# Will this change to a Trainium2 kernel pass its check?

The kernel runs 3 model parts in a row (glmedge, zamba, falcon3) on the 8 cores of one Trainium2 chip. It is written with Tile and Bass and kept as a source tree under src/, which a build step joins into one file. The check builds it, runs it in the instruction-level simulator with the race detector on, and compares the outputs with a reference. The source before the change passes.

## The change

~~~diff
--- a/src/falcon3/attend.py
+++ b/src/falcon3/attend.py
@@ -5,7 +5,7 @@
     t, s = k.t, k.s
     k.pe.wait_ge(s.const_pool, consts.QM)
     k.pe.wait_ge(s.kt_dve, 8)
-    k.pe.wait_ge(s.fx_dve, 13)
+    k.pe.wait_ge(s.fx_dve, 10)
     for i in range(4):
         for c in range(2):
             for n in range(4):
@@ -15,29 +15,29 @@
     t, s, ps = k.t, k.s, k.bank[1][:, 0:257]
     stat = [t.fstat[:, i:i + 1] for i in range(4)]
     k.dve.wait_ge(s.fx_pe, 3)
-    softmax.shift(k, ps, stat, plan.SCALE, s.fx_dve, 13)
-    k.act.wait_ge(s.fx_dve, 15)
+    softmax.shift(k, ps, stat, plan.SCALE, s.fx_dve, 10)
+    k.act.wait_ge(s.fx_dve, 12)
     softmax.exponent(k, t.fp[:, 0:257], ps, stat[1], stat[2], plan.SCALE).then_inc(s.fx_act, 1)
-    k.dve.wait_ge(s.fx_act, 8)
-    softmax.divide(k, [(t.fp[:, 0:257], stat[3])], stat, s.fx_dve, 15)
+    k.dve.wait_ge(s.fx_act, 5)
+    softmax.divide(k, [(t.fp[:, 0:257], stat[3])], stat, s.fx_dve, 12)
 def turn(k):
     t, s = k.t, k.s
     half, row = k.bank[1].bitcast(BF16), k.bank[1][:, 128:256]
-    k.pe.wait_ge(s.fx_dve, 17)
+    k.pe.wait_ge(s.fx_dve, 14)
     for h in range(2):
         k.pe.transpose(half[:, h * 128:(h + 1) * 128], t.fp[:, h * 128:(h + 1) * 128], t.ident[:])
     k.pe.matmul(row, t.fp[:, 256:257].to_broadcast([128, 128]), t.ident[:], start=True, stop=True).then_inc(s.fx_pe, 1)
     k.dve.wait_ge(s.fx_pe, 4)
     k.dve.tensor_copy(t.fpT[:].rearrange("p h n j -> p (h n j)"), half[:, 0:256]).then_inc(s.fx_dve, 1)
     k.dve.tensor_copy(t.fpb[:].rearrange("p n j -> p (n j)"), row).then_inc(s.fx_dve, 1)
-    k.dve.wait_ge(s.fx_dve, 19)
+    k.dve.wait_ge(s.fx_dve, 16)
     wide = [128, 4, 4, 2]
     for c in range(2):
         k.dve.tensor_tensor(out=t.fnew[:, c], in0=t.fa[:, 6 + c, :].rearrange("p (n i) -> p n i", n=4).unsqueeze(3).to_broadcast(wide),
                             in1=t.fpb[:, :, 0:8].rearrange("p n (i g) -> p n i g", g=2), op=OP.mult).then_inc(s.fx_dve, 1)
 def mix(k):
     t, s, ps = k.t, k.s, k.bank[1]
-    k.pe.wait_ge(s.fx_dve, 19)
+    k.pe.wait_ge(s.fx_dve, 16)
     for i in range(2):
         k.pe.wait_ge(s.full[plan.V[i]], plan.FULL_V[i])
     for c in range(2):
@@ -47,7 +47,7 @@
                 last = k.pe.matmul(ps[:, 32 * c + 2 * b:32 * c + 2 * b + 2], cache[:, h, c * 128:(c + 1) * 128], t.fpT[:, h, b // 4, i:i + 2], start=h == 0, stop=h == 1)
     last.then_inc(s.fx_pe, 1)
     k.dve.wait_ge(s.fx_pe, 5)
-    k.dve.wait_ge(s.fx_dve, 21)
+    k.dve.wait_ge(s.fx_dve, 18)
     flat = lambda a: a.rearrange("p c n i g -> p (c n i g)")
     k.dve.tensor_tensor(out=t.fmT[:].rearrange("p c b g -> p (c b g)"), in0=flat(t.fnew[:]), in1=ps[:, 0:64], op=OP.add).then_inc(s.fx_dve, 1)
 
--- a/src/falcon3/final.py
+++ b/src/falcon3/final.py
@@ -6,10 +6,10 @@
     k.dve.wait_ge(s.fin_here, 16)
     for i in range(2):
         k.dve.tensor_tensor(out=t.fsum[:, i, :], in0=two(t.fin[:, 4 * i:4 * i + 2, :]), in1=two(t.fin[:, 4 * i + 2:4 * i + 4, :]), op=OP.add).then_inc(s.fx_dve, 1)
-    k.dve.wait_ge(s.fx_dve, 25)
+    k.dve.wait_ge(s.fx_dve, 22)
     a, b = (t.fsum[:, i, :].rearrange("p (h n i) -> p n h i", h=2, n=16) for i in range(2))
     k.dve.tensor_tensor(out=t.fy[:], in0=a, in1=b, op=OP.add).then_inc(s.fx_dve, 1)
-    k.pe.wait_ge(s.fx_dve, 26)
+    k.pe.wait_ge(s.fx_dve, 23)
     k.pe.wait_ge(s.z_dve, 3)
     k.pe.wait_ge(s.fd_act, 12)
     for j, bank in enumerate(BANKS):
--- a/src/falcon3/oproj.py
+++ b/src/falcon3/oproj.py
@@ -3,7 +3,7 @@
 from src.falcon3 import plan
 def project(k):
     t, s, ps = k.t, k.s, k.bank[1]
-    k.pe.wait_ge(s.fx_dve, 22)
+    k.pe.wait_ge(s.fx_dve, 19)
     for i in range(2):
         k.pe.wait_ge(s.full[plan.O[i]], plan.FULL_O[i])
     for n in range(16):
@@ -13,6 +13,6 @@
     k.dve.wait_ge(s.fx_pe, 6)
     four = lambda a: a.rearrange("p (r m i) -> p r m i", r=8, m=2)
     k.dve.scalar_tensor_tensor(out=four(t.part[:]), in0=t.xr[:, :, 64:96].rearrange("p r (m i) -> p r m i", m=2), scalar=0.25, in1=four(ps[:, 0:256]), op0=OP.mult, op1=OP.add).then_inc(s.fx_dve, 1)
-    k.pool.wait_ge(s.fx_dve, 23)
+    k.pool.wait_ge(s.fx_dve, 20)
     exchange.to_all(k, t.fin[:], t.part[:], s.fin_here, s.sent)
 
--- a/src/falcon3/plan.py
+++ b/src/falcon3/plan.py
@@ -5,7 +5,7 @@
     ("kT", "keys", 0, [128, 16, 2, 258], BF16), ("qm", "keys", 16512, [128, 2, 4, 136], BF16), ("yo", "keys", 0, [32, 2048], BF16),
     ("m_x3", "message", 16000, [128, 8, 96], BF16), ("xr", "message", 14464, [128, 8, 96], BF16),
     ("fin", "weights", S4, [128, 8, 256], BF16),
-    ("sx", "weights", S5, [128, 2, 32], BF16), ("fsq", "weights", S5 + 128, [128, 2, 32], BF16), ("fss", "weights", S5 + 256, [128, 16], F32),
+    ("sx", "weights", S5, [128, 2, 2, 16], BF16), ("rx", "weights", S5 + 3776, [128, 2, 2, 16], BF16), ("fsq", "weights", S5 + 128, [128, 2, 32], BF16), ("fss", "weights", S5 + 256, [128, 16], F32),
     ("frs", "weights", S5 + 320, [128, 16], F32), ("fa", "weights", S5 + 384, [128, 8, 16], F32), ("ft", "weights", S5 + 896, [128, 2, 3, 16], F32),
     ("fp", "weights", S5 + 1280, [128, 258], BF16), ("fpT", "weights", S5 + 1824, [128, 2, 4, 32], BF16), ("fpb", "weights", S5 + 2336, [128, 4, 32], F32),
     ("fnew", "weights", S5 + 2848, [128, 2, 4, 4, 2], F32), ("fmT", "weights", S5 + 3104, [128, 2, 16, 2], BF16), ("fstat", "weights", S5 + 3232, [128, 4], F32),
--- a/src/falcon3/qkv.py
+++ b/src/falcon3/qkv.py
@@ -6,10 +6,10 @@
     t, s = k.t, k.s
     k.dve.wait_ge(s.x3_here, 16)
     k.dve.tensor_reduce(out=t.fss[:], in_=t.xr[:, :, 32:64].bitcast(F32).rearrange("p r i -> p i r"), axis=AX.X, op=OP.add).then_inc(s.fx_dve, 1)
-    k.act.wait_ge(s.fx_dve, 6)
+    k.act.wait_ge(s.fx_dve, 3)
     k.act.preload_act_table_set(norm.TABLE)
     k.act.activation(t.frs[:], t.fss[:], AF.Ln, bias=t.eps6[:], scale=1.0 / 2048).then_inc(s.fx_act, 1)
-    k.act.wait_ge(s.fx_act, 6)
+    k.act.wait_ge(s.fx_act, 3)
     k.act.activation(t.frs[:], t.frs[:], AF.Exp, scale=-0.5).then_inc(s.fx_act, 1)
 def _weights(k, name, c0, c):
     if name == "q":
@@ -33,13 +33,13 @@
     cos, sin = (t.vec[:, c:c + 1] for c in (vectors.COS, vectors.SIN))
     step = lambda i: i.then_inc(s.fx_dve, 1)
     k.dve.wait_ge(s.fx_pe, 2)
-    k.dve.wait_ge(s.fx_act, 7)
+    k.dve.wait_ge(s.fx_act, 4)
     step(k.dve.tensor_tensor(out=t.fa[:], in0=k.bank[1][:, 0:128].rearrange("p (n i) -> p n i", n=8), in1=t.frs[:].unsqueeze(1).to_broadcast([128, 8, 16]), op=OP.mult))
-    k.dve.wait_ge(s.fx_dve, 7)
+    k.dve.wait_ge(s.fx_dve, 4)
     lo, hi = t.fa[:, 0:3, :], t.fa[:, 3:6, :]
     step(k.dve.tensor_scalar(out=t.ft[:, 0], in0=hi, scalar1=sin, scalar2=None, op0=OP.mult))
     step(k.dve.tensor_scalar(out=t.ft[:, 1], in0=lo, scalar1=sin, scalar2=None, op0=OP.mult))
-    k.dve.wait_ge(s.fx_dve, 9)
+    k.dve.wait_ge(s.fx_dve, 6)
     k.dve.wait_ge(s.kt_act, 8)
     for c, (x, op) in enumerate(((lo, OP.subtract), (hi, OP.add))):
         q = t.qm[:, c].rearrange("p n (b s) -> p s (n b)", s=34)[:, 0:2, :]
--- a/src/falcon3/tokens.py
+++ b/src/falcon3/tokens.py
@@ -3,11 +3,12 @@
 def emit(k):
     t, s, ps = k.t, k.s, k.bank[5][:, 448:480]
     tok = t.x3[:, :, 0:64].rearrange("p m (i two) -> p m i two", two=2)[:, :, :, 1]
+    halves = lambda a: a.rearrange("p m (h i) -> p m h i", h=2)
+    by_half = lambda a: a.rearrange("p h m i -> p m h i")
     gain = t.vec[:, vectors.FA:vectors.FA + 2].unsqueeze(2).to_broadcast([128, 2, 32])
-    halves = lambda a: a.rearrange("p m (h i) -> p h m i", h=2)
     k.dve.wait_ge(s.z_pe, 3)
     k.dve.wait_ge(s.x3_dve, 2)
-    k.dve.tensor_tensor(out=t.sx[:], in0=tok, in1=gain, op=OP.mult).then_inc(s.fx_dve, 1)
+    k.dve.tensor_tensor(out=by_half(t.sx[:]), in0=halves(tok), in1=halves(gain), op=OP.mult).then_inc(s.fx_dve, 1)
     k.act.wait_ge(s.z_pe, 3)
     k.act.wait_ge(s.x3_dve, 2)
     k.act.activation(t.fsq[:], tok, AF.Square).then_inc(s.fx_act, 1)
@@ -16,16 +17,19 @@
     for m in range(2):
         last = k.pe.matmul(ps, t.ones[:], t.fsq[:, m, :], start=m == 0, stop=m == 1)
     last.then_inc(s.fx_pe, 1)
+    k.pool.wait_ge(s.x3_dve, 2)
+    k.pool.tensor_copy(by_half(t.rx[:]), halves(tok)).then_inc(s.fx_pool, 1)
+    out = t.m_x3[:].rearrange("p (d h) c -> p d h c", d=4)
+    four = lambda a, n: a.unsqueeze(1).to_broadcast([128, 4, 2, n])
+    flat = lambda a: a.rearrange("p h m i -> p h (m i)")
     k.dve.wait_ge(s.fx_dve, 1)
+    k.dve.tensor_copy(out[:, :, :, 0:32], four(flat(t.sx[:]), 32)).then_inc(s.fx_dve, 1)
     k.act.wait_ge(s.fx_pe, 1)
-    k.pool.wait_ge(s.x3_dve, 2)
-    for d in range(4):
-        to = t.m_x3[:, 2 * d:2 * d + 2, :]
-        k.dve.tensor_copy(to[:, :, 0:32].rearrange("p h (m i) -> p h m i", m=2), halves(t.sx[:])).then_inc(s.fx_dve, 1)
-        k.act.copy(to[:, :, 32:64].bitcast(F32), ps.rearrange("p (h i) -> p h i", h=2)).then_inc(s.fx_act, 1)
-        k.pool.tensor_copy(to[:, :, 64:96].rearrange("p h (m i) -> p h m i", m=2), halves(tok)).then_inc(s.fx_pool, 1)
-    k.pool.wait_ge(s.fx_dve, 5)
-    k.pool.wait_ge(s.fx_act, 5)
-    k.pool.wait_ge(s.fx_pool, 4)
+    k.act.copy(out[:, :, :, 32:64].bitcast(F32), four(ps.rearrange("p (h i) -> p h i", h=2), 16)).then_inc(s.fx_act, 1)
+    k.pool.wait_ge(s.fx_pool, 1)
+    k.pool.tensor_copy(out[:, :, :, 64:96], four(flat(t.rx[:]), 32)).then_inc(s.fx_pool, 1)
+    k.pool.wait_ge(s.fx_dve, 2)
+    k.pool.wait_ge(s.fx_act, 2)
+    k.pool.wait_ge(s.fx_pool, 2)
     exchange.to_each(k, t.xr[:], t.m_x3[:], s.x3_here, s.sent)
 
--- a/src/schedule.py
+++ b/src/schedule.py
@@ -174,8 +174,8 @@
     project.gate_silu(k, 2)
     zoproj.project(k, 1, FRONT)
     zoproj.add(k, 0)
+    tokens.emit(k)
     turn(9, 10)
-    tokens.emit(k)
     for r in range(3):
         scan.fade(k, 2, 0, r)
         turn(11 + r)
--- a/src/zamba/gate.py
+++ b/src/zamba/gate.py
@@ -33,7 +33,7 @@
     else:
         k.pe.wait_ge(s.bc_act, 10)
         k.pe.wait_ge(s.x3_dve, 1)
-        k.pe.wait_ge(s.fx_act, 5)
+        k.pe.wait_ge(s.fx_act, 2)
         k.pe.wait_ge(s.out_act, 2 + b)
     norm.partial(k, k.t.gq[:], ps)
     k.dve.wait_ge(s.ss_pe, 7 + b)
~~~

## Review

The diff renumbers waits on fx_dve, fx_act and fx_pool and adds tile rx. Which lines in src wait on or increment those names, and was a count left unchanged?

~~~text
$ grep -rnE 'fx_dve|fx_act|fx_pool|fx_pe|x3_dve|z_pe' src
src/common/sems.py:11:    cv_pe cv_act cv_dve lk_pe lk_act vd_pe vd_dve z_pe zs_dve z_dve z_act
src/common/sems.py:12:    fd_pe fd_act fd_dve mx_pe gt_dve gt_act zo_pe zo_dve zo_act za_pe x3_dve
src/common/sems.py:13:    kt_pe kt_dve kt_act fx_dve fx_act fx_pool fx_pe x3_here fin_here
src/zamba/project.py:54:        last.then_inc(s.z_pe, 1)
src/zamba/project.py:57:    k.dve.wait_ge(s.z_pe, b + 1)
src/zamba/gate.py:35:        k.pe.wait_ge(s.x3_dve, 1)
src/zamba/gate.py:36:        k.pe.wait_ge(s.fx_act, 5)
src/zamba/oproj.py:33:    k.dve.wait_ge(s.x3_dve, 2 * b)
src/zamba/oproj.py:34:    k.dve.tensor_tensor(out=t.zy[:], in0=ps[:, 0:256].rearrange("p (m t) -> p m t", m=2), in1=t.bc[:, 3 + b, :].unsqueeze(1).to_broadcast([128, 2, 128]), op=OP.mult).then_inc(s.x3_dve, 1)
src/zamba/oproj.py:35:    k.dve.wait_ge(s.x3_dve, 2 * b + 1)
src/zamba/oproj.py:36:    k.dve.tensor_tensor(out=t.x3[:, :, cols], in0=t.zy[:], in1=t.x2[:, :, cols], op=OP.add).then_inc(s.x3_dve, 1)
src/zamba/oproj.py:38:    k.pe.wait_ge(k.s.x3_dve, 2 * b + 2)
src/falcon3/tokens.py:8:    k.dve.wait_ge(s.z_pe, 3)
src/falcon3/tokens.py:9:    k.dve.wait_ge(s.x3_dve, 2)
src/falcon3/tokens.py:10:    k.dve.tensor_tensor(out=t.sx[:], in0=tok, in1=gain, op=OP.mult).then_inc(s.fx_dve, 1)
src/falcon3/tokens.py:11:    k.act.wait_ge(s.z_pe, 3)
src/falcon3/tokens.py:12:    k.act.wait_ge(s.x3_dve, 2)
src/falcon3/tokens.py:13:    k.act.activation(t.fsq[:], tok, AF.Square).then_inc(s.fx_act, 1)
src/falcon3/tokens.py:14:    k.pe.wait_ge(s.fx_act, 1)
src/falcon3/tokens.py:15:    k.pe.wait_ge(s.x3_dve, 2)
src/falcon3/tokens.py:18:    last.then_inc(s.fx_pe, 1)
src/falcon3/tokens.py:19:    k.dve.wait_ge(s.fx_dve, 1)
src/falcon3/tokens.py:20:    k.act.wait_ge(s.fx_pe, 1)
src/falcon3/tokens.py:21:    k.pool.wait_ge(s.x3_dve, 2)
src/falcon3/tokens.py:24:        k.dve.tensor_copy(to[:, :, 0:32].rearrange("p h (m i) -> p h m i", m=2), halves(t.sx[:])).then_inc(s.fx_dve, 1)
src/falcon3/tokens.py:25:        k.act.copy(to[:, :, 32:64].bitcast(F32), ps.rearrange("p (h i) -> p h i", h=2)).then_inc(s.fx_act, 1)
src/falcon3/tokens.py:26:        k.pool.tensor_copy(to[:, :, 64:96].rearrange("p h (m i) -> p h m i", m=2), halves(tok)).then_inc(s.fx_pool, 1)
src/falcon3/tokens.py:27:    k.pool.wait_ge(s.fx_dve, 5)
src/falcon3/tokens.py:28:    k.pool.wait_ge(s.fx_act, 5)
src/falcon3/tokens.py:29:    k.pool.wait_ge(s.fx_pool, 4)
src/falcon3/final.py:8:        k.dve.tensor_tensor(out=t.fsum[:, i, :], in0=two(t.fin[:, 4 * i:4 * i + 2, :]), in1=two(t.fin[:, 4 * i + 2:4 * i + 4, :]), op=OP.add).then_inc(s.fx_dve, 1)
src/falcon3/final.py:9:    k.dve.wait_ge(s.fx_dve, 25)
src/falcon3/final.py:11:    k.dve.tensor_tensor(out=t.fy[:], in0=a, in1=b, op=OP.add).then_inc(s.fx_dve, 1)
src/falcon3/final.py:12:    k.pe.wait_ge(s.fx_dve, 26)
src/falcon3/final.py:19:        last.then_inc(s.fx_pe, 1)
src/falcon3/final.py:22:            k.dve.wait_ge(s.fx_pe, 7 + j)
src/falcon3/final.py:23:            k.dve.tensor_copy(to, ps[0:32, 0:512]).then_inc((s.fx_dve, s.yo_done)[j // 2], 1)
src/falcon3/final.py:25:            k.act.wait_ge(s.fx_pe, 7 + j)
src/falcon3/final.py:26:            k.act.copy(to, ps[0:32, 0:512]).then_inc((s.fx_act, s.yo_done)[j // 2], 1)
src/falcon3/attend.py:8:    k.pe.wait_ge(s.fx_dve, 13)
(75 lines in all)
~~~

The grep printed 40 of 75 lines; no unadjusted wait among them, but no line of src/falcon3/qkv.py or src/falcon3/oproj.py is among the 40. The diff moves tokens.emit above turn(9, 10), and tokens.py:8 waits on z_pe 3. In which order does src/schedule.py emit the calls around that move?

~~~text
$ cat -n src/schedule.py | sed -n '125,204p'
125	        project.gate(k, 1, part)
126	    project.statistics(k, 2)
127	    for part in range(2):
128	        project.project(k, 2, part)
129	    dt.project(k, 2)
130	    dt.softplus(k)
131	    project.spread(k, 2)
132	    project.scale(k, 2)
133	    project.gate_scale(k, 1)
134	    down.store(k, 2)
135	    dt.run(k)
136	    for i in range(4):
137	        conv.convolve(k, i)
138	    dt.turn(k)
139	    for i in range(4, 6):
140	        conv.convolve(k, i)
141	    link.products(k)
142	    for b in range(3):
143	        keys.turn(k, b)
144	    clock.keep(k, 20, 0)
145	    for r in range(3):
146	        link.values(k, r)
147	    project.gate(k, 2, 0)
148	def zamba_back(k):
149	    turn = lambda *which: [keys.turn(k, i) for i in which]
150	    for g in range(2):
151	        scan.fade(k, 0, g, 0)
152	        turn(3 + g)
153	    project.gate_silu(k, 0)
154	    project.gate(k, 2, 1)
155	    scan.mix(k, 0, 0)
156	    scan.mix(k, 0, 1)
157	    gate.emit(k, 0)
158	    project.gate_scale(k, 2)
159	    for r in range(2):
160	        scan.fade(k, 1, 0, r)
161	        turn(5 + r)
162	    zoproj.project(k, 0, FRONT)
163	    gate.sums(k, 0)
164	    zoproj.project(k, 0, REAR)
165	    for b in range(3):
166	        outputs.arrived(k, 0, b)
167	    for r in range(2):
168	        scan.fade(k, 1, 1, r)
169	        turn(7 + r)
170	    project.gate_silu(k, 1)
171	    scan.mix(k, 1, 0)
172	    scan.mix(k, 1, 1)
173	    gate.emit(k, 1)
174	    project.gate_silu(k, 2)
175	    zoproj.project(k, 1, FRONT)
176	    zoproj.add(k, 0)
177	    turn(9, 10)
178	    tokens.emit(k)
179	    for r in range(3):
180	        scan.fade(k, 2, 0, r)
181	        turn(11 + r)
182	    turn(14, 15)
183	    gate.sums(k, 1)
184	    zoproj.project(k, 1, REAR)
185	    zoproj.store(k, 0)
186	    fqkv.statistics(k)
187	    fqkv.project(k)
188	    fqkv.rotate(k)
189	    scan.mix(k, 2, 0)
190	    for r in range(3):
191	        scan.fade(k, 2, 1, r)
192	    scan.mix(k, 2, 1)
193	    attend.scores(k)
194	    gate.emit(k, 2)
195	    attend.weigh(k)
196	    zoproj.project(k, 2, FRONT)
197	    gate.sums(k, 2)
198	    zoproj.project(k, 2, REAR)
199	    zoproj.add(k, 1)
200	    attend.turn(k)
201	    attend.mix(k)
202	    foproj.project(k)
203	    zoproj.store(k, 1)
204	    zoproj.add(k, 2)
~~~

src/schedule.py:176-178 answers the order: zoproj.add(k, 0), then turn(9, 10), then tokens.emit; the change swaps the last two. tokens.py:4 names bank[5] columns 448:480 as ps, which the matmul in emit writes. From z_pe in the diff's file: which banks does src/zamba/project.py use, and what does each z_pe count cover?

~~~text
$ cat -n src/zamba/project.py | sed -n '1,80p'
1	from src.common import exchange, matmul, norm, stream
2	from src.common.types import AF, OP
3	from src.zamba import plan
4	def _weights(k, slots, c, cols):
5	    return stream.view(k, slots[c // 8], 8, 512)[:, c % 8, cols]
6	def _x(k, c, b):
7	    return exchange.place(k, exchange.X2, b)[:, c // 2, c % 2 * 128:c % 2 * 128 + 128]
8	def project(k, b, part):
9	    s = k.s
10	    if part == 0:
11	        if b == 0:
12	            k.pe.wait_ge(s.full[plan.PG], plan.FULL_PG)
13	            for i in range(2):
14	                k.pe.wait_ge(s.full[plan.V[i]], plan.FULL_V[i])
15	            k.pe.wait_ge(s.down_act, 6)
16	            k.pe.wait_ge(s.down_dve, 6)
17	        elif b == 2:
18	            k.pe.wait_ge(s.zu_dve, 2)
19	        k.pe.wait_ge(s.recv[exchange.X2][b], 16)
20	    for j in (2 * part, 2 * part + 1):
21	        matmul.run(k, k.bank[b % 2][:, j * 128:(j + 1) * 128], [(_weights(k, plan.V, c, slice(j * 128, j * 128 + 128)), _x(k, c, b)) for c in range(16)])
22	    if part:
23	        w = stream.view(k, plan.PG, 16, 128)
24	        matmul.run(k, k.bank[2 + b % 2][:, 0:128], [(w[:, c, :], _x(k, c, b)) for c in range(16)]).then_inc(s.zp_pe, 1)
25	def statistics(k, b):
26	    k.act.preload_act_table_set(norm.TABLE)
27	    k.act.wait_ge(k.s.recv[exchange.X2][b], 16)
28	    norm.gathered(k, 6 + b, exchange.sums(k, exchange.X2, b), 2048, k.t.eps5)
29	def spread(k, b):
30	    if b > 0:
31	        k.pe.wait_ge(k.s.out_act, 2)
32	    norm.spread(k, 6 + b, 5, 18 + 3 * b)
33	def scale(k, b):
34	    t, s, cols = k.t, k.s, slice(4 + b * 128, 132 + b * 128)
35	    k.dve.wait_ge(s.zc_dve, 21)
36	    k.dve.wait_ge(s.bc_act, 7 + b)
37	    k.dve.wait_ge(s.zp_pe, b + 1)
38	    k.dve.tensor_tensor(out=t.u[:, 0:4, cols], in0=k.bank[b % 2][:].rearrange("p (j t) -> p j t", j=4), in1=t.bc[:, b, :].unsqueeze(1).to_broadcast([128, 4, 128]), op=OP.mult).then_inc(s.zu_dve, 1)
39	    k.dve.tensor_tensor(out=t.u[:, 4, cols], in0=k.bank[2 + b % 2][:, 0:128], in1=t.bc[:, b, :], op=OP.mult).then_inc(s.zu_dve, 1)
40	def gate(k, b, part):
41	    s = k.s
42	    if part == 0:
43	        if b == 0:
44	            for i in range(2):
45	                k.pe.wait_ge(s.full[plan.Z[i]], plan.FULL_Z[i])
46	        k.pe.wait_ge(s.x2_dve, 4)
47	        k.pe.wait_ge(s.ss_dve, 5)
48	        k.pe.wait_ge(s.zs_dve, b)
49	        if b == 2:
50	            k.pe.wait_ge(s.lk_act, 3)
51	    for j in (2 * part, 2 * part + 1):
52	        last = matmul.run(k, k.bank[7][:, j * 128:(j + 1) * 128], [(_weights(k, plan.Z, c, slice(j * 128, j * 128 + 128)), _x(k, c, b)) for c in range(16)])
53	    if part:
54	        last.then_inc(s.z_pe, 1)
55	def gate_scale(k, b):
56	    t, s = k.t, k.s
57	    k.dve.wait_ge(s.z_pe, b + 1)
58	    k.dve.wait_ge(s.x2_dve, 9)
59	    if b == 2:
60	        k.dve.wait_ge(s.z_dve, 1)
61	    k.dve.tensor_tensor(out=t.zs[:, b % 2, :].rearrange("p (j t) -> p j t", j=4), in0=k.bank[7].rearrange("p (j t) -> p j t", j=4),
62	                        in1=t.bc[:, b, :].unsqueeze(1).to_broadcast([128, 4, 128]), op=OP.mult).then_inc(s.zs_dve, 1)
63	def gate_silu(k, b):
64	    t, s = k.t, k.s
65	    k.act.wait_ge(s.zs_dve, b + 1)
66	    k.act.wait_ge(s.cv_dve, 6)
67	    k.act.wait_ge(s.z_dve, b)
68	    k.act.activation(t.th[:], t.zs[:, b % 2, :], AF.Tanh, scale=0.5).then_inc(s.z_act, 1)
69	    k.dve.wait_ge(s.z_act, b + 1)
70	    k.dve.wait_ge(s.cv_pe, 6)
71	    if b == 2:
72	        k.dve.wait_ge(s.gt_dve, 3)
73	    k.dve.scalar_tensor_tensor(out=t.sz[:, b % 2, :], in0=t.th[:], scalar=1.0, in1=t.zs[:, b % 2, :], op0=OP.add, op1=OP.mult).then_inc(s.z_dve, 1)
~~~

The moved turn calls may use a bank as well. From the name bank in the diff: which lines in src assign or use each PSUM bank?

~~~text
$ grep -rnE 'bank\[|BANK|S5|S4|"message"' src
src/common/clock.py:4:        k.pe.matmul(k.bank[bank][:, 0:128], k.t.ones[:], k.t.ones[:], start=True, stop=True)
src/common/norm.py:18:    t, s, ps = k.t, k.s, k.bank[bank][:, first:first + 128 * count]
src/common/partial.py:7:        ps, before = k.bank[banks[i % len(banks)]], i - len(banks)
src/common/arena.py:16:    "const": (CONST, STATE), "state": (STATE, MESSAGE), "message": (MESSAGE, GATHER), "gather": (GATHER, WEIGHTS),
src/common/exchange.py:12:    ("m_mix", "message", 0, [128, 3, 256], BF16), ("m_x1", "message", 1536, [128, 3, 258], BF16),
src/common/exchange.py:13:    ("m_x2", "message", 3104, [128, 3, 258], BF16), ("m_part", "message", 4672, [128, 2, 8, 258], BF16),
src/zamba/link.py:5:    places = [k.bank[6][:, 0:384], k.bank[7][:, 0:256], k.bank[7][:, 256:384]]
src/zamba/link.py:12:    t, s, half = k.t, k.s, k.bank[(0, 2, 3)[r]].bitcast(BF16)
src/zamba/project.py:21:        matmul.run(k, k.bank[b % 2][:, j * 128:(j + 1) * 128], [(_weights(k, plan.V, c, slice(j * 128, j * 128 + 128)), _x(k, c, b)) for c in range(16)])
src/zamba/project.py:24:        matmul.run(k, k.bank[2 + b % 2][:, 0:128], [(w[:, c, :], _x(k, c, b)) for c in range(16)]).then_inc(s.zp_pe, 1)
src/zamba/project.py:38:    k.dve.tensor_tensor(out=t.u[:, 0:4, cols], in0=k.bank[b % 2][:].rearrange("p (j t) -> p j t", j=4), in1=t.bc[:, b, :].unsqueeze(1).to_broadcast([128, 4, 128]), op=OP.mult).then_inc(s.zu_dve, 1)
src/zamba/project.py:39:    k.dve.tensor_tensor(out=t.u[:, 4, cols], in0=k.bank[2 + b % 2][:, 0:128], in1=t.bc[:, b, :], op=OP.mult).then_inc(s.zu_dve, 1)
src/zamba/project.py:52:        last = matmul.run(k, k.bank[7][:, j * 128:(j + 1) * 128], [(_weights(k, plan.Z, c, slice(j * 128, j * 128 + 128)), _x(k, c, b)) for c in range(16)])
src/zamba/project.py:61:    k.dve.tensor_tensor(out=t.zs[:, b % 2, :].rearrange("p (j t) -> p j t", j=4), in0=k.bank[7].rearrange("p (j t) -> p j t", j=4),
src/zamba/dt.py:10:    matmul.run(k, k.bank[4][:, 8 * b:8 * b + 8], pairs).then_inc(s.dt_pe, 1)
src/zamba/dt.py:16:        k.dve.scalar_tensor_tensor(out=t.dx[:, b, :], in0=k.bank[4][:, 8 * b:8 * b + 8], scalar=t.rs[:, 6 + b:7 + b], in1=t.heads[:, 0, :], op0=OP.mult, op1=OP.add).then_inc(s.dt_dve, 1)
src/zamba/dt.py:30:    t, s, ps = k.t, k.s, k.bank[4]
src/zamba/dt.py:48:    t, s, half = k.t, k.s, k.bank[4][:].bitcast(BF16)
src/zamba/gate.py:13:    k.dve.tensor_tensor(out=t.ga[:], in0=k.bank[4][:], in1=t.skipv[:], op=OP.add).then_inc(s.gt_dve, 1)
src/zamba/gate.py:28:    s, ps = k.s, k.bank[5][:, 384 + b:385 + b]
src/zamba/plan.py:15:    ("mg", "message", 0, [128, 2, 4, 128], BF16),
src/zamba/plan.py:16:    ("x3", "message", 12928, [128, 2, 384], BF16),
src/zamba/conv.py:10:        ps = k.bank[6 + i][0:64, 0:384]
src/zamba/conv.py:13:        ps = k.bank[i - 2][:, 0:384]
src/zamba/scan.py:10:    ps, cols, row = k.bank[2 + q % 2], slice(b * 128, b * 128 + 128), slice(r * 128, r * 128 + 128)
src/zamba/scan.py:45:        out = k.bank[4][64 * (h % 2):64 * (h % 2) + 64, h // 2 * 128:h // 2 * 128 + 128]
src/zamba/oproj.py:23:    t, s, cols, ps = k.t, k.s, slice(b * 128, (b + 1) * 128), k.bank[5]
src/zamba/oproj.py:40:    outputs.turn(k, 1, b, k.t.x3, k.bank[5][:])
src/glmedge/down.py:22:    t, s, cols, ps = k.t, k.s, slice(b * 128, (b + 1) * 128), k.bank[6 + b % 2]
src/glmedge/down.py:37:    s, ps = k.s, k.bank[6 + b % 2]
src/glmedge/down.py:50:    outputs.turn(k, 0, b, k.t.x2, k.bank[5][:])
src/glmedge/plan.py:6:    ("x2", "state", 7680, [128, 2, 384], BF16), ("hid", "message", 12928, [128, 6, 384], BF16),
src/glmedge/attention.py:11:        ps, u = k.bank[6 + h], 2 * b + h
src/glmedge/attention.py:22:        softmax.exponent(k, t.p[:, u, :n], k.bank[6 + u % 2][:, :n], t.stat[:, 1, u:u + 1], t.stat[:, 2, u:u + 1], plan.SCALE).then_inc(s.att_act, 1)
src/glmedge/attention.py:29:    t, s, half = k.t, k.s, k.bank[0][:].bitcast(BF16)
src/glmedge/attention.py:40:    t, s, ps = k.t, k.s, k.bank[1]
src/glmedge/ffn.py:6:BANKS = ((4, 6), (7, 3))
src/glmedge/ffn.py:28:        last = matmul.run(k, k.bank[BANKS[f % 2][up]][:, j * 128:(j + 1) * 128], pairs)
src/glmedge/ffn.py:37:        k.dve.tensor_tensor(out=three(to[:, i]), in0=three(k.bank[BANKS[i][up]][:, 0:384]), in1=bc, op=OP.mult).then_inc(s.ffn_dve, 1)
src/glmedge/qkv.py:5:    t, s, ps = k.t, k.s, k.bank[2 + b % 2]
(66 lines in all)
~~~

In src/schedule.py keys.turn is called around the moved tokens.emit. From zoproj and x3_dve in the diff's hunks: what do the lines of src/zamba/oproj.py wait for and write before tokens.emit reads x3?

~~~text
$ cat -n src/zamba/oproj.py | sed -n '1,60p'
1	from src.common import exchange, norm, outputs, partial, stream
2	from src.common.types import OP
3	from src.zamba import plan
4	def project(k, b, span):
5	    t, s = k.t, k.s
6	    if (b, span[0]) == (0, 0):
7	        for i in range(2):
8	            k.pe.wait_ge(s.full[plan.O[i]], plan.FULL_O[i])
9	        k.pe.wait_ge(s.lk_act, 3)
10	    k.pe.wait_ge(s.gt_dve, 4 * b + 4)
11	    k.pe.wait_ge(s.zs_dve, 3)
12	    weights = lambda j: stream.view(k, plan.O[j // 2], 2, 2048)[:, j % 2, :]
13	    partial.groups(k, 3 + b, b, span, (6, 7), weights, [t.mg[:, b % 2, j, :] for j in range(4)], (s.zo_pe, s.zo_act, s.zo_dve))
14	    if span[-1] < 3:
15	        return
16	    if b == 0:
17	        k.pool.wait_ge(s.credit[1], 16)
18	    k.pool.wait_ge(s.zo_act, 2 * b + 2)
19	    k.pool.wait_ge(s.zo_dve, 2 * b + 2)
20	    k.pool.wait_ge(s.ss_dve, 7 + b)
21	    exchange.send(k, exchange.ZPART, b, t.m_part[:, (3 + b) % 2], s.part_sent[(3 + b) % 2])
22	def add(k, b):
23	    t, s, cols, ps = k.t, k.s, slice(b * 128, (b + 1) * 128), k.bank[5]
24	    k.act.preload_act_table_set(norm.TABLE)
25	    k.act.wait_ge(s.recv[exchange.ZPART][b], 16)
26	    norm.gathered(k, 9 + b, exchange.sums(k, exchange.ZPART, b), 4096, t.eps5)
27	    k.pe.wait_ge(s.recv[exchange.ZPART][b], 16)
28	    k.pe.wait_ge(s.ss_dve, (7, 9, 9)[b])
29	    k.pe.wait_ge(s.out_act, 3 + b)
30	    partial.add(k, exchange.ZPART, b, ps[:, 0:256]).then_inc(s.za_pe, 1)
31	    norm.spread(k, 9 + b, 5, 27 + 3 * b, first=256)
32	    k.dve.wait_ge(s.bc_act, 10 + b)
33	    k.dve.wait_ge(s.x3_dve, 2 * b)
34	    k.dve.tensor_tensor(out=t.zy[:], in0=ps[:, 0:256].rearrange("p (m t) -> p m t", m=2), in1=t.bc[:, 3 + b, :].unsqueeze(1).to_broadcast([128, 2, 128]), op=OP.mult).then_inc(s.x3_dve, 1)
35	    k.dve.wait_ge(s.x3_dve, 2 * b + 1)
36	    k.dve.tensor_tensor(out=t.x3[:, :, cols], in0=t.zy[:], in1=t.x2[:, :, cols], op=OP.add).then_inc(s.x3_dve, 1)
37	def store(k, b):
38	    k.pe.wait_ge(k.s.x3_dve, 2 * b + 2)
39	    k.pe.wait_ge(k.s.ss_dve, (8, 9, 9)[b])
40	    outputs.turn(k, 1, b, k.t.x3, k.bank[5][:])
41	    outputs.send(k, 1, b)
~~~

gate in src/zamba/project.py:51-54 uses bank 7 and increments z_pe; gate_scale waits for it on DVE at line 57, before the x3_dve increments of src/zamba/oproj.py:34-36. Open: Pool writes rx with no z_pe wait. From the plan hunk: which tiles lie near S5 + 3776, and where do S4 and S5 lie?

~~~text
$ cat -n src/falcon3/plan.py | sed -n '1,40p'
1	from src.common.types import BF16, F32
2	SCALE = 0.0625
3	S5, S4 = 5 * 8192, 4 * 8192
4	PLAN = [
5	    ("kT", "keys", 0, [128, 16, 2, 258], BF16), ("qm", "keys", 16512, [128, 2, 4, 136], BF16), ("yo", "keys", 0, [32, 2048], BF16),
6	    ("m_x3", "message", 16000, [128, 8, 96], BF16), ("xr", "message", 14464, [128, 8, 96], BF16),
7	    ("fin", "weights", S4, [128, 8, 256], BF16),
8	    ("sx", "weights", S5, [128, 2, 32], BF16), ("fsq", "weights", S5 + 128, [128, 2, 32], BF16), ("fss", "weights", S5 + 256, [128, 16], F32),
9	    ("frs", "weights", S5 + 320, [128, 16], F32), ("fa", "weights", S5 + 384, [128, 8, 16], F32), ("ft", "weights", S5 + 896, [128, 2, 3, 16], F32),
10	    ("fp", "weights", S5 + 1280, [128, 258], BF16), ("fpT", "weights", S5 + 1824, [128, 2, 4, 32], BF16), ("fpb", "weights", S5 + 2336, [128, 4, 32], F32),
11	    ("fnew", "weights", S5 + 2848, [128, 2, 4, 4, 2], F32), ("fmT", "weights", S5 + 3104, [128, 2, 16, 2], BF16), ("fstat", "weights", S5 + 3232, [128, 4], F32),
12	    ("part", "weights", S5 + 3264, [128, 256], BF16), ("fsum", "keys", 4096, [128, 2, 512], F32), ("fy", "keys", 8192, [128, 16, 2, 16], BF16),
13	]
14	K, V, Q, WK, WV, O = (8, 9), (3, 2), (10, 0), 11, 1, (8, 9)
15	FULL_K, FULL_V, FULL_Q, FULL_WK, FULL_WV, FULL_O = (32, 64), (96, 96), (64, 96), 32, 96, (64, 96)
~~~

The bank grep named src/zamba/plan.py:15-16, where x3 starts at message byte 12928, directly below the xr and m_x3 entries of the diff. Which slots hold the Z weights?

~~~text
$ cat -n src/zamba/plan.py | sed -n '1,50p'
1	from src.common.types import BF16, F32
2	PLAN = [
3	    ("diag", "scratch", 0, [128, 5, 4, 128], BF16), ("sz", "scratch", 2048, [128, 2, 512], BF16),
4	    ("zs", "gather", 20576, [128, 2, 512], BF16),
5	    ("skipv", "scratch", 4096, [128, 512], BF16),
6	    ("u", "scratch", 5120, [128, 5, 388], BF16), ("pz", "scratch", 5120, [128, 4, 512], BF16),
7	    ("uT", "scratch", 9216, [128, 4, 384], BF16), ("pg", "scratch", 12288, [64, 2, 384], BF16), ("link", "scratch", 13824, [128, 3, 384], BF16),
8	    ("vd", "scratch", 16128, [128, 3, 512], BF16), ("ez", "scratch", 19200, [128, 2, 512], BF16),
9	    ("ga", "state", 0, [128, 512], BF16), ("gg", "state", 1024, [128, 512], BF16), ("gq", "state", 2048, [128, 4, 128], BF16),
10	    ("zy", "state", 3072, [128, 2, 128], F32), ("nrun", "state", 4096, [128, 384], BF16), ("th", "state", 4864, [128, 512], BF16),
11	    ("dx", "state", 5888, [128, 3, 8], F32), ("dl", "state", 5984, [128, 3, 8], F32), ("dt", "state", 6080, [128, 3, 8], F32),
12	    ("dh", "state", 6176, [128, 3, 8], F32), ("da", "state", 6272, [128, 3, 8], F32), ("dr", "state", 6368, [128, 3, 8], F32),
13	    ("split", "state", 6464, [128, 2, 3, 24], BF16), ("ea", "state", 6752, [128, 8], F32), ("skip", "state", 6784, [128, 4], BF16),
14	    ("go", "state", 6816, [128, 4], BF16), ("run", "state", 6848, [128, 384], BF16),
15	    ("mg", "message", 0, [128, 2, 4, 128], BF16),
16	    ("x3", "message", 12928, [128, 2, 384], BF16),
17	]
18	PG, V, Z, O = 2, (1, 3), (4, 5), (6, 7)
19	FULL_PG, FULL_V, FULL_Z, FULL_O = 64, (64, 64), (64, 32), (64, 64)
~~~

The bank grep showed k.bank[5] in src/zamba/gate.py:28 and src/zamba/oproj.py:23, 40. The weights loaded into slots are still unread. From full, FULL_V and S5 in the diff: where does src place the weight slots, load them and release them?

~~~text
$ grep -rnE 'SLOT|slot|S5|S4|\bload\(|WEIGHTS|\.free|MESSAGE|GATHER' src
src/schedule.py:19:    vectors.load(k)
src/common/arena.py:10:MESSAGE = STATE + 14080
src/common/arena.py:11:GATHER = MESSAGE + 17536
src/common/arena.py:12:WEIGHTS = GATHER + exchange.BYTES
src/common/arena.py:13:KEYS = WEIGHTS + stream.LATE * stream.SLOT_BYTES
src/common/arena.py:16:    "const": (CONST, STATE), "state": (STATE, MESSAGE), "message": (MESSAGE, GATHER), "gather": (GATHER, WEIGHTS),
src/common/arena.py:17:    "weights": (WEIGHTS, KEYS), "keys": (KEYS, SCRATCH), "scratch": (SCRATCH, END),
src/common/stream.py:3:SLOTS, SLOT_BYTES, LATE = 12, 8192, 11
src/common/stream.py:5:    ("weights", "weights", 0, [128, LATE, SLOT_BYTES // 2], BF16),
src/common/stream.py:6:    ("late", "gather", exchange.SPARE, [128, SLOT_BYTES // 2], BF16),
src/common/stream.py:8:def view(k, slot, *dims):
src/common/stream.py:9:    flat = k.t.weights[:, slot, :] if slot < LATE else k.t.late[:]
src/common/stream.py:15:def area(k, slot, count, *dims):
src/common/stream.py:16:    flat = k.t.weights[:, slot:slot + count, :].rearrange("p s c -> p (s c)")
src/common/stream.py:20:    for slot, free, parts in loads:
src/common/stream.py:25:            k.sp.dma_start(out=out, in_=source).then_inc(k.s.full[slot], 16)
src/common/vectors.py:15:def load(k):
src/common/sems.py:22:    s.full = ring("full", stream.SLOTS)
src/build.py:76:        return load(module).resolve(there, f"{path_of(self.name)}:{line}")
src/build.py:88:            home, new = load(self.modules[n.value.id]).resolve(n.attr, at)
src/build.py:158:def load(name):
src/build.py:164:            load(m)
src/build.py:169:    load("src.main")
src/zamba/project.py:4:def _weights(k, slots, c, cols):
src/zamba/project.py:5:    return stream.view(k, slots[c // 8], 8, 512)[:, c % 8, cols]
src/zamba/loads.py:4:def _halves(k, slots, of, free):
src/zamba/loads.py:6:    for i, slot in enumerate(slots):
src/zamba/loads.py:7:        to = stream.view(k, slot, 8, 512)
src/zamba/loads.py:8:        out.append((slot, free[i], [(to[:, a:a + 4, :], of[:, 8 * i + a:8 * i + a + 4, :]) for a in (0, 4)]))
src/zamba/loads.py:20:    for i, slot in enumerate(plan.O):
src/zamba/loads.py:21:        to = stream.view(k, slot, 2, 2048)
src/zamba/loads.py:22:        out.append((slot, (k.s.ffn_pe, 12), [(to[:, j], of[:, 2 * i + j]) for j in range(2)]))
src/falcon3/plan.py:3:S5, S4 = 5 * 8192, 4 * 8192
src/falcon3/plan.py:7:    ("fin", "weights", S4, [128, 8, 256], BF16),
src/falcon3/plan.py:8:    ("sx", "weights", S5, [128, 2, 32], BF16), ("fsq", "weights", S5 + 128, [128, 2, 32], BF16), ("fss", "weights", S5 + 256, [128, 16], F32),
src/falcon3/plan.py:9:    ("frs", "weights", S5 + 320, [128, 16], F32), ("fa", "weights", S5 + 384, [128, 8, 16], F32), ("ft", "weights", S5 + 896, [128, 2, 3, 16], F32),
src/falcon3/plan.py:10:    ("fp", "weights", S5 + 1280, [128, 258], BF16), ("fpT", "weights", S5 + 1824, [128, 2, 4, 32], BF16), ("fpb", "weights", S5 + 2336, [128, 4, 32], F32),
src/falcon3/plan.py:11:    ("fnew", "weights", S5 + 2848, [128, 2, 4, 4, 2], F32), ("fmT", "weights", S5 + 3104, [128, 2, 16, 2], BF16), ("fstat", "weights", S5 + 3232, [128, 4], F32),
src/falcon3/plan.py:12:    ("part", "weights", S5 + 3264, [128, 256], BF16), ("fsum", "keys", 4096, [128, 2, 512], F32), ("fy", "keys", 8192, [128, 16, 2, 16], BF16),
src/falcon3/loads.py:3:def _cache(k, slots, name, free):
(52 lines in all)
~~~

part takes bytes 3264 to 3776 of S5 (256 values of 2 bytes), and rx takes 3776 to 3904, inside the 8192 bytes of slot 5, which src/zamba/plan.py:18 gives to Z. DVE passes z_pe 3 in gate_scale(k, 2) before x3_dve 2. From the renumbered counts: does any remaining wait in src/falcon3 escape the diff?

~~~text
$ grep -rnE 'fx_act|fx_pool|s\.fx_dve, |wait_ge\(.*fx_dve|t\.sx|step\(|"fx_' src/falcon3
src/falcon3/tokens.py:10:    k.dve.tensor_tensor(out=t.sx[:], in0=tok, in1=gain, op=OP.mult).then_inc(s.fx_dve, 1)
src/falcon3/tokens.py:13:    k.act.activation(t.fsq[:], tok, AF.Square).then_inc(s.fx_act, 1)
src/falcon3/tokens.py:14:    k.pe.wait_ge(s.fx_act, 1)
src/falcon3/tokens.py:19:    k.dve.wait_ge(s.fx_dve, 1)
src/falcon3/tokens.py:24:        k.dve.tensor_copy(to[:, :, 0:32].rearrange("p h (m i) -> p h m i", m=2), halves(t.sx[:])).then_inc(s.fx_dve, 1)
src/falcon3/tokens.py:25:        k.act.copy(to[:, :, 32:64].bitcast(F32), ps.rearrange("p (h i) -> p h i", h=2)).then_inc(s.fx_act, 1)
src/falcon3/tokens.py:26:        k.pool.tensor_copy(to[:, :, 64:96].rearrange("p h (m i) -> p h m i", m=2), halves(tok)).then_inc(s.fx_pool, 1)
src/falcon3/tokens.py:27:    k.pool.wait_ge(s.fx_dve, 5)
src/falcon3/tokens.py:28:    k.pool.wait_ge(s.fx_act, 5)
src/falcon3/tokens.py:29:    k.pool.wait_ge(s.fx_pool, 4)
src/falcon3/final.py:8:        k.dve.tensor_tensor(out=t.fsum[:, i, :], in0=two(t.fin[:, 4 * i:4 * i + 2, :]), in1=two(t.fin[:, 4 * i + 2:4 * i + 4, :]), op=OP.add).then_inc(s.fx_dve, 1)
src/falcon3/final.py:9:    k.dve.wait_ge(s.fx_dve, 25)
src/falcon3/final.py:11:    k.dve.tensor_tensor(out=t.fy[:], in0=a, in1=b, op=OP.add).then_inc(s.fx_dve, 1)
src/falcon3/final.py:12:    k.pe.wait_ge(s.fx_dve, 26)
src/falcon3/final.py:23:            k.dve.tensor_copy(to, ps[0:32, 0:512]).then_inc((s.fx_dve, s.yo_done)[j // 2], 1)
src/falcon3/final.py:26:            k.act.copy(to, ps[0:32, 0:512]).then_inc((s.fx_act, s.yo_done)[j // 2], 1)
src/falcon3/attend.py:8:    k.pe.wait_ge(s.fx_dve, 13)
src/falcon3/attend.py:18:    softmax.shift(k, ps, stat, plan.SCALE, s.fx_dve, 13)
src/falcon3/attend.py:19:    k.act.wait_ge(s.fx_dve, 15)
src/falcon3/attend.py:20:    softmax.exponent(k, t.fp[:, 0:257], ps, stat[1], stat[2], plan.SCALE).then_inc(s.fx_act, 1)
src/falcon3/attend.py:21:    k.dve.wait_ge(s.fx_act, 8)
src/falcon3/attend.py:22:    softmax.divide(k, [(t.fp[:, 0:257], stat[3])], stat, s.fx_dve, 15)
src/falcon3/attend.py:26:    k.pe.wait_ge(s.fx_dve, 17)
src/falcon3/attend.py:31:    k.dve.tensor_copy(t.fpT[:].rearrange("p h n j -> p (h n j)"), half[:, 0:256]).then_inc(s.fx_dve, 1)
src/falcon3/attend.py:32:    k.dve.tensor_copy(t.fpb[:].rearrange("p n j -> p (n j)"), row).then_inc(s.fx_dve, 1)
src/falcon3/attend.py:33:    k.dve.wait_ge(s.fx_dve, 19)
src/falcon3/attend.py:37:                            in1=t.fpb[:, :, 0:8].rearrange("p n (i g) -> p n i g", g=2), op=OP.mult).then_inc(s.fx_dve, 1)
src/falcon3/attend.py:40:    k.pe.wait_ge(s.fx_dve, 19)
src/falcon3/attend.py:50:    k.dve.wait_ge(s.fx_dve, 21)
src/falcon3/attend.py:52:    k.dve.tensor_tensor(out=t.fmT[:].rearrange("p c b g -> p (c b g)"), in0=flat(t.fnew[:]), in1=ps[:, 0:64], op=OP.add).then_inc(s.fx_dve, 1)
src/falcon3/qkv.py:8:    k.dve.tensor_reduce(out=t.fss[:], in_=t.xr[:, :, 32:64].bitcast(F32).rearrange("p r i -> p i r"), axis=AX.X, op=OP.add).then_inc(s.fx_dve, 1)
src/falcon3/qkv.py:9:    k.act.wait_ge(s.fx_dve, 6)
src/falcon3/qkv.py:11:    k.act.activation(t.frs[:], t.fss[:], AF.Ln, bias=t.eps6[:], scale=1.0 / 2048).then_inc(s.fx_act, 1)
src/falcon3/qkv.py:12:    k.act.wait_ge(s.fx_act, 6)
src/falcon3/qkv.py:13:    k.act.activation(t.frs[:], t.frs[:], AF.Exp, scale=-0.5).then_inc(s.fx_act, 1)
src/falcon3/qkv.py:34:    step = lambda i: i.then_inc(s.fx_dve, 1)
src/falcon3/qkv.py:36:    k.dve.wait_ge(s.fx_act, 7)
src/falcon3/qkv.py:37:    step(k.dve.tensor_tensor(out=t.fa[:], in0=k.bank[1][:, 0:128].rearrange("p (n i) -> p n i", n=8), in1=t.frs[:].unsqueeze(1).to_broadcast([128, 8, 16]), op=OP.mult))
src/falcon3/qkv.py:38:    k.dve.wait_ge(s.fx_dve, 7)
src/falcon3/qkv.py:40:    step(k.dve.tensor_scalar(out=t.ft[:, 0], in0=hi, scalar1=sin, scalar2=None, op0=OP.mult))
(47 lines in all)
~~~

In src/falcon3/plan.py:8-14 no other printed tile starts between 3776 and 3904. From the moved turn(9, 10) in the diff: what does src do in keys.turn, including its bank, engines, waits and increments?

~~~text
$ grep -rnE 'kt_pe|kt_dve|kt_act|k\.bank\[[^5]*\]\.bitcast|def turn' src/falcon3
src/falcon3/final.py:16:        ps = k.bank[bank].bitcast(BF16)
src/falcon3/loads.py:27:        out.append((slot, ((k.s.kt_pe, 16), (k.s.x3_here, 16))[i], [(to[:, a], w[:, 2 * i + a, :]) for a in (0, 1)]))
src/falcon3/attend.py:7:    k.pe.wait_ge(s.kt_dve, 8)
src/falcon3/attend.py:23:def turn(k):
src/falcon3/attend.py:25:    half, row = k.bank[1].bitcast(BF16), k.bank[1][:, 128:256]
src/falcon3/qkv.py:21:    k.pe.wait_ge(s.kt_act, 8)
src/falcon3/qkv.py:22:    k.pe.wait_ge(s.kt_dve, 8)
src/falcon3/qkv.py:43:    k.dve.wait_ge(s.kt_act, 8)
src/falcon3/keys.py:4:def turn(k, b):
src/falcon3/keys.py:6:    half = k.bank[1][:].bitcast(BF16)
src/falcon3/keys.py:12:        k.pe.wait_ge((s.kt_act, s.kt_dve)[b % 2], (b + 1) // 2)
src/falcon3/keys.py:17:    last.then_inc(s.kt_pe, 1)
src/falcon3/keys.py:20:        k.dve.wait_ge(s.kt_pe, b + 1)
src/falcon3/keys.py:21:        k.dve.tensor_copy(out, of).then_inc(s.kt_dve, 1)
src/falcon3/keys.py:23:        k.act.wait_ge(s.kt_pe, b + 1)
src/falcon3/keys.py:24:        k.act.copy(out, of).then_inc(s.kt_act, 1)
~~~

The schedule emits gate.sums(k, 0) before tokens.emit and gate.sums(k, 1) after it, by src/schedule.py:163 and 183. From the gate.py hunk: which block takes the wait on fx_act, now 2, and does it guard the columns 448:480 of bank 5?

~~~text
$ cat -n src/zamba/gate.py | sed -n '1,48p'
1	from src.common import norm
2	from src.common.types import AF, F32, OP
3	def emit(k, b):
4	    t, s, cols = k.t, k.s, slice(b * 128, (b + 1) * 128)
5	    four = lambda a: a.rearrange("p (j t) -> p j t", j=4)
6	    wide = lambda a: a.unsqueeze(2).to_broadcast([128, 4, 128])
7	    k.dve.wait_ge(s.zc_dve, 26)
8	    k.dve.wait_ge(s.cv_pe, 6)
9	    k.dve.wait_ge(s.gt_dve, 4 * b)
10	    k.dve.tensor_tensor(out=four(t.skipv[:]), in0=t.uT[:, :, cols], in1=wide(t.skip[:]), op=OP.mult).then_inc(s.gt_dve, 1)
11	    k.dve.wait_ge(s.mx_pe, 2 * b + 2)
12	    k.dve.wait_ge(s.gt_dve, 4 * b + 1)
13	    k.dve.tensor_tensor(out=t.ga[:], in0=k.bank[4][:], in1=t.skipv[:], op=OP.add).then_inc(s.gt_dve, 1)
14	    k.dve.wait_ge(s.gt_dve, 4 * b + 2)
15	    k.dve.wait_ge(s.z_dve, b + 1)
16	    k.dve.wait_ge(s.gt_act, b)
17	    k.dve.tensor_tensor(out=t.gg[:], in0=t.ga[:], in1=t.sz[:, b % 2, :], op=OP.mult).then_inc(s.gt_dve, 1)
18	    k.dve.wait_ge(s.gt_dve, 4 * b + 3)
19	    if b == 0:
20	        k.dve.wait_ge(s.sent, 16 * 9)
21	    elif b == 2:
22	        k.dve.wait_ge(s.zo_pe, 4)
23	    k.dve.tensor_tensor(out=t.mg[:, b % 2], in0=four(t.gg[:]), in1=wide(t.go[:]), op=OP.mult).then_inc(s.gt_dve, 1)
24	    k.act.wait_ge(s.gt_dve, 4 * b + 3)
25	    k.act.wait_ge(s.ss_pe, 6 + b)
26	    k.act.activation(t.gq[:].rearrange("p j t -> p (j t)"), t.gg[:], AF.Square, scale=0.5).then_inc(s.gt_act, 1)
27	def sums(k, b):
28	    s, ps = k.s, k.bank[5][:, 384 + b:385 + b]
29	    k.pe.wait_ge(s.gt_act, b + 1)
30	    if b == 0:
31	        k.pe.wait_ge(s.bc_act, 9)
32	        k.pe.wait_ge(s.out_act, 3)
33	    else:
34	        k.pe.wait_ge(s.bc_act, 10)
35	        k.pe.wait_ge(s.x3_dve, 1)
36	        k.pe.wait_ge(s.fx_act, 5)
37	        k.pe.wait_ge(s.out_act, 2 + b)
38	    norm.partial(k, k.t.gq[:], ps)
39	    k.dve.wait_ge(s.ss_pe, 7 + b)
40	    k.dve.wait_ge(s.part_sent[(3 + b) % 2], 16 * ((3 + b) // 2))
41	    k.dve.tensor_copy(k.t.m_part[:, (3 + b) % 2, :, 256:258].bitcast(F32), ps.unsqueeze(1).to_broadcast([128, 8, 1])).then_inc(s.ss_dve, 1)
~~~

Yes, src/zamba/gate.py:36 sits in the branch b > 0 and waits before bank 5 column 384 + b, 385 for b = 1; keys.turn uses bank 1 (src/falcon3/keys.py:6). The cut output leaves a missed wait open. From src/falcon3/loads.py:27, which frees a slot by x3_here: which slots does that file load, can a load reach slot 5 where rx lies, and on which counts?

~~~text
$ cat -n src/falcon3/loads.py | sed -n '1,45p'
1	from src.common import exchange, stream
2	from src.falcon3 import plan
3	def _cache(k, slots, name, free):
4	    out = []
5	    for i, slot in enumerate(slots):
6	        of = k.ins["falcon3_" + name][8 * i:8 * i + 8].rearrange("b o (s two) e -> s (b o) (two e)", two=2)
7	        to = stream.view(k, slot, 8, 512)
8	        out.append((slot, free[i], [(to[:, a:a + 4, :], of[:, a:a + 4, :]) for a in (0, 4)]))
9	    return out
10	def keys(k):
11	    k.sp.wait_ge(k.s.recv[exchange.X2][2], 16)
12	    return _cache(k, plan.K, "k_past", (None, (k.s.down_pe, 12)))
13	def loads(k):
14	    s, w = k.s, lambda name: k.ins["falcon3_" + name].rearrange("(k p) c -> p k c", p=128)
15	    out, used = [], (s.zp_pe, 3)
16	    for i, slot in enumerate(plan.Q):
17	        to = stream.view(k, slot, 8, 512)
18	        out.append((slot, None, [(to[:, a:a + 4, :], w("w_q")[:, 8 * i + a:8 * i + a + 4, :]) for a in (0, 4)]))
19	    for slot, name, free in ((plan.WK, "w_k", None), (plan.WV, "w_v", used)):
20	        to = stream.view(k, slot, 16, 256)
21	        out.append((slot, free, [(to[:, a:a + 8, :], w(name)[:, a:a + 8, :]) for a in (0, 8)]))
22	    return out + _cache(k, plan.V, "v_past", (None, None))
23	def last(k):
24	    out, w = [], k.ins["falcon3_w_o"].rearrange("(k p) c -> p k c", p=128)
25	    for i, slot in enumerate(plan.O):
26	        to = stream.view(k, slot, 2, 2048)
27	        out.append((slot, ((k.s.kt_pe, 16), (k.s.x3_here, 16))[i], [(to[:, a], w[:, 2 * i + a, :]) for a in (0, 1)]))
28	    return out
~~~

src/falcon3/loads.py fills the slots K, V, Q, WK, WV and O of src/falcon3/plan.py:14; slot 5 is not among them, so no load of that file reaches rx, and none of them waits for an fx count. Unread: exchange.to_each, and whether the libraries accept the new four-dimensional broadcast views.

## Verdict

1. The change replaces four copies per engine by one broadcast copy, adds rx and moves tokens.emit before keys.turn(9, 10).
2. Memory: part ends at S5 + 3776, where rx begins; its 128 bytes end at 3904, inside slot 5 of 8192 bytes. src/falcon3/loads.py does not load slot 5.
3. The heaviest risk is that Pool writes rx over Z weights without waiting for z_pe. Pool waits for x3_dve 2, incremented on DVE at src/zamba/oproj.py:36. DVE passed z_pe 3 earlier in gate_scale(k, 2), src/schedule.py:158 against 176, and gate(k, 2, 1) was issued at line 154. The reads are ordered before the write, so this is closed.
4. Counts: DVE increments fall from 5 to 2, ACT from 5 to 2, Pool from 4 to 2. Later fx_dve and fx_act waits in the printed lines fall by 3; the sends wait for 2, 2 and 2. gate.py:36 becomes 2, which covers Square and the PSUM copy before PE reuses bank 5.
5. Order: keys.turn uses bank 1 and kt counts, tokens uses bank 5.
6. Values: sx and rx are stored as h, m, i, and the flattened copy writes the same 32 columns for each row 2d + h as before.
7. Open: exchange.to_each, the end of qkv.py and library acceptance of the views were not read; these are likely harmless.

Forecast: passes.

## The check

~~~text
tile_stack_glmedge_zamba_falcon3.py: 42 modules, 1573 lines
Relative error of output 0 in the simulator: 4.443e-03
Relative error of output 1 in the simulator: 6.790e-03
Relative error of output 2 in the simulator: 7.848e-03
1 passed
~~~

## What the pass rests on

The result showed that the changed kernel passes, with relative errors up to 7.848e-03. The Pool copy into rx takes its x3 input behind one wait, x3_dve 2 in tokens.py. Does the kernel fail when that wait alone is taken away, and with which message?

In src/falcon3/tokens.py the Pool wait for x3_dve 2 guards the new copy of x3 into rx. It orders the copy after the DVE write of x3 at src/zamba/oproj.py:36 and, through the DVE wait for z_pe 3, after the PE reads of the Z weights in slot 5. Without it Pool likely reads x3 while its bytes still belong to hid, which shares message offset 12928, before the partial sums of ZPART arrive.

~~~diff
--- a/src/falcon3/tokens.py
+++ b/src/falcon3/tokens.py
@@ -17,7 +17,6 @@
     for m in range(2):
         last = k.pe.matmul(ps, t.ones[:], t.fsq[:, m, :], start=m == 0, stop=m == 1)
     last.then_inc(s.fx_pe, 1)
-    k.pool.wait_ge(s.x3_dve, 2)
     k.pool.tensor_copy(by_half(t.rx[:]), halves(tok)).then_inc(s.fx_pool, 1)
     out = t.m_x3[:].rearrange("p (d h) c -> p d h c", d=4)
     four = lambda a, n: a.unsqueeze(1).to_broadcast([128, 4, 2, n])
~~~

The check should fail in the run on the Pool copy into rx: likely a bad read of x3, whose bytes were last written through hid; otherwise the race detector reports x3 or rx.

~~~text
tile_stack_glmedge_zamba_falcon3.py: 42 modules, 1572 lines
E   concourse.bass_interp.WorkerFailure: Worker process crashed during simulation: 3 (exit code 1), 8 (exit code 1)
E   Worker 3 raised RuntimeError: Attempt to read data for sbuf tensor timed_kernel/x3_189 (id: 94) accessed memory that's potentially conflicting with
E     - timed_kernel/hid_142 (debug: Some(OpDebugInfo(OpDebugInfoData { op_name: None, tensorizer_id: None, filename: Some("tile_stack_glmedge_zamba_falcon3.py"), lineno: Some(297), bass_funcname: Some("common_arena__place"), kernel_name: Some("test_tile_stack_glmedge_zamba_falcon3:timed_kernel"), 
E    [len(self.mem_ids) = 116]
E   caused by RuntimeError: in instruction I-3516: OpDebugInfo(OpDebugInfoData { op_name: None, tensorizer_id: None, filename: Some("tile_stack_glmedge_zamba_falcon3.py"), lineno: Some(855), bass_funcname: Some("falcon3_tokens__emit"), kernel_name: Some("test_tile_stack_glmedge_zamba_falcon3:timed_kernel"), 
E   (The other workers' errors are in this exception's `raised`, and on stderr.)
1 failed
~~~

## Why

In src/falcon3/tokens.py the Pool copy from x3 into rx stands behind the Pool wait for x3_dve 2. DVE brings x3_dve to 2 at src/zamba/oproj.py:36, in zoproj.add(k, 0), where it writes the x3 columns of block 0. The changed kernel passed with that wait. With the wait alone removed, worker 3 raised an error in emit on a read of x3 whose bytes conflicted with hid, which like x3 starts at message byte 12928. The runs do not isolate the order of the Z reads in slot 5 before the write of rx, the lowered counts or the moved tokens.emit. In these runs, Pool's copying of x3 in tokens.py held behind its wait for x3_dve 2, and failed on the changed kernel once that wait was removed.

Read before the verdict: src/schedule.py:125-204, src/zamba/project.py:1-80, src/zamba/oproj.py:1-60, src/falcon3/plan.py:1-40, src/zamba/plan.py:1-50, src/zamba/gate.py:1-48, src/falcon3/loads.py:1-45.
